# Will this change to a Trainium2 kernel pass its check?

The kernel runs 3 model parts in a row (dcn, ernie, nllbd) on the 8 cores of one Trainium2 chip. It is written with Tile and Bass and kept as a source tree under src/, which a build step joins into one file. The check builds it, runs it in the instruction-level simulator with the race detector on, and compares the outputs with a reference. The source before the change passes.

## The change

~~~diff
--- a/src/dcn/layers.py
+++ b/src/dcn/layers.py
@@ -73,7 +73,8 @@
         h2 = [a for who in ("own", "oth") for part in ("h2a", "h2b") for a in cross.chunks(f"{part}_{who}", k[f"{part}_{who}"], 2)]
         marks = cross.product(f, "w_d3", h2, (4, 5))
         scaled = norm.join(k, s, "A", f.ready["statA_oth"] + f.ready["scaledA"] + f.ready["scaledR"])
-        weights.fold_in(k, s, "w_q", "ernie_g_a", f.ready["w_q"])
+        for name in ("w_q", "w_k", "w_v"):
+            weights.fold_in(k, s, name, "ernie_g_a", f.ready[name])
         for mark in (scaled, *marks):
             s.wait(k.dve, mark)
         ended = output.added(k, s, "yA", (4, 5))
--- a/src/nllbd/memory.py
+++ b/src/nllbd/memory.py
@@ -17,9 +17,8 @@
             for c in range(8):
                 t = nc.tensor.transpose(out[:, c * 128 : c * 128 + 128], rows[:, i, chunk_columns(c)], k["ident"][:, :])
             ready = s.PE.mark(t)
-            engine, line, copy = (k.act, s.ACT, nc.scalar.copy) if i % 2 else (k.dve, s.DVE, nc.vector.tensor_copy)
-            s.wait(engine, ready)
-            mark = line.mark(copy(memT[:, :, i * 128 : i * 128 + 128], out.rearrange("p (c t) -> p c t", c=8)))
+            s.wait(k.act, ready)
+            mark = s.ACT.mark(nc.scalar.copy(memT[:, :, i * 128 : i * 128 + 128], out.rearrange("p (c t) -> p c t", c=8)))
             copied = [mark] if i == 0 else copied
             s.done(mark, bank, memT)
         s.done(ready, rows)
--- a/src/schedule.py
+++ b/src/schedule.py
@@ -29,21 +29,20 @@
     stream.issue("nllbd", [nllbd_weights.loads(k, name) for name in ("n_qkv", "n_cq", "n_o", "n_co", "n_up", "n_down")], 1)
 def between(k, stream, sums):
     k.at("a_qkv")
-    weights.fold(k, ["w_k", "w_v"], "ernie_g_a")
-    vectors(k)
-    memory.turn(k, (6, 7))
+    with exchange.gather(k, k["y_allB"][:, :, :], "b") as send:
+        output.join_rest(k, sums)
+        vectors(k)
+        memory.turn(k, (6, 7))
+        output.add_rest(k, (4, 5))
+        send(flat(k["yB"]))
     memory.project(k, (6, 7))
     own_tokens(k, stream.rank, A)
     stream_on(k, stream)
-    with exchange.gather(k, k["y_allB"][:, :, :], "b") as send:
-        project.scales(k, A, k.bank(3))
-        output.join_rest(k, sums)
-        project.wave_a(k, A)
-        project.values(k, A, k.bank(0))
-        k.at("a_attn")
-        attend_a.weights(k, A)
-        output.add_rest(k, (4, 5))
-        send(flat(k["yB"]))
+    project.scales(k, A, k.bank(3))
+    project.wave_a(k, A)
+    project.values(k, A, k.bank(0))
+    k.at("a_attn")
+    attend_a.weights(k, A)
 def ernie(k, stream, beside):
     with exchange.swap(k, k["partsA"][:, :, :], "a1") as send:
         attend_a.mix(k, A)
@@ -55,14 +54,14 @@
         output.rows_of_e(k, k.bank(4))
         send([k["rowsE"][:, :]])
     k.at("a_o")
-    beside("rA0 rA1 fg")
+    beside("p0 scales p1 rA0")
     with exchange.gather(k, k["h2_allA"][:, :, :], "a0") as send:
         tokens.out_residual(k, A, k.bank(0))
-        beside("p0 scales")
+        beside("p2")
         tokens.out_norm(k, A, k.bank(1))
         send(flat(k["h2A"]))
     k.at("a_mlp")
-    beside("p1 p2 p3 turns rA2")
+    beside("fg p3 turns rA1 rA2")
     with exchange.swap(k, k["partsA"][:, :, :], "a1") as send:
         for m in range(3):
             both = k.bank(m)
~~~

## Review

The diff moves the fold of w_k and w_v out of between() in src/schedule.py into src/dcn/layers.py, and reorders memory.turn, the y_allB gather and the beside steps. From the first hunk of schedule.py: where do own_tokens, stream_on and the beside steps stand in between() and ernie()?

~~~text
$ cat -n src/schedule.py | sed -n '1,80p'
1	from src.common import columns, consts, exchange
2	from src.common.arena import BF, Arena
3	from src.common.kernel import Kernel
4	from src.common.stream import Stream
5	from src.common.views import flat, heads, own_tokens
6	from src.dcn import layers, load, output
7	from src.dcn import plan as dcn_plan
8	from src.dcn.config import COLUMNS
9	from src.ernie import attend_a, mlp, project, share, tables, tokens, wave_b, weights
10	from src.ernie import plan as ernie_plan
11	from src.ernie.config import A
12	from src.nllbd import attend, memory, state
13	from src.nllbd import mlp as nllbd_mlp
14	from src.nllbd import plan as nllbd_plan
15	from src.nllbd import weights as nllbd_weights
16	from src.nllbd.config import V
17	STAGES = "start dcn a_qkv a_attn a_e a_o a_mlp a_down n_self n_cross n_mlp b_o b_mlp b_down end".split()
18	TOTAL = 207 * 1024
19	TABLES = "natural_log_exp_and_others"
20	def open_kernel(tc, ins, outs):
21	    constants, end = consts.plan(203 * 1024, 158 * 1024, "start", "end")
22	    tables = []
23	    for name, wide, rows_at, turned in (("v0", 4, 162, "dcn"), ("v1", 4, 140, "a_down"), ("v2", 1, 141, "a_down")):
24	        table, end = columns.plan(end, name, wide, rows_at * 1024, turned)
25	        tables.append(table)
26	    return Kernel(tc, ins, outs, Arena(tc, [dcn_plan.plan(), ernie_plan.plan(), nllbd_plan.plan(), constants, *tables], STAGES, TOTAL))
27	def stream_on(k, stream):
28	    stream.issue("ernie", weights.others(k), 2)
29	    stream.issue("nllbd", [nllbd_weights.loads(k, name) for name in ("n_qkv", "n_cq", "n_o", "n_co", "n_up", "n_down")], 1)
30	def between(k, stream, sums):
31	    k.at("a_qkv")
32	    weights.fold(k, ["w_k", "w_v"], "ernie_g_a")
33	    vectors(k)
34	    memory.turn(k, (6, 7))
35	    memory.project(k, (6, 7))
36	    own_tokens(k, stream.rank, A)
37	    stream_on(k, stream)
38	    with exchange.gather(k, k["y_allB"][:, :, :], "b") as send:
39	        project.scales(k, A, k.bank(3))
40	        output.join_rest(k, sums)
41	        project.wave_a(k, A)
42	        project.values(k, A, k.bank(0))
43	        k.at("a_attn")
44	        attend_a.weights(k, A)
45	        output.add_rest(k, (4, 5))
46	        send(flat(k["yB"]))
47	def ernie(k, stream, beside):
48	    with exchange.swap(k, k["partsA"][:, :, :], "a1") as send:
49	        attend_a.mix(k, A)
50	        share.all_of(k, A, "mix W_o A", "w_o", k["mixA"], (0, 1, 2, 3))
51	        send(heads(k["shareA"]))
52	    k.at("a_e")
53	    root0 = k.nc.dram_tensor("root0", [8, 64, 512], BF)
54	    with exchange.to_root(k, [root0[:, :, :]], "r0") as send:
55	        output.rows_of_e(k, k.bank(4))
56	        send([k["rowsE"][:, :]])
57	    k.at("a_o")
58	    beside("rA0 rA1 fg")
59	    with exchange.gather(k, k["h2_allA"][:, :, :], "a0") as send:
60	        tokens.out_residual(k, A, k.bank(0))
61	        beside("p0 scales")
62	        tokens.out_norm(k, A, k.bank(1))
63	        send(flat(k["h2A"]))
64	    k.at("a_mlp")
65	    beside("p1 p2 p3 turns rA2")
66	    with exchange.swap(k, k["partsA"][:, :, :], "a1") as send:
67	        for m in range(3):
68	            both = k.bank(m)
69	            mlp.products(k, A, m, both[:, :256], both[:, 256:])
70	            mlp.activate(k, A, m, both[:, :256], both[:, 256:])
71	        k.act.preload_act_table_set(TABLES)
72	        share.all_of(k, A, "hid W_down A", "w_down", k["hidA"], (3, 0, 1, 2))
73	        send(heads(k["shareA"]))
74	    k.at("a_down")
75	    beside("fq s0 s1 s2 s3 rA3")
76	    with exchange.gather(k, k["x3_all"][:, :, :], "a0") as send:
77	        tokens.down_residual(k, A, k.bank(0))
78	        send(flat(k["odd"]))
79	    beside("s4 s5 s6 s7")
80	    return root0
~~~

The lines showed between() folding w_k and w_v at a_qkv, line 32, and ernie() calling beside with step names at lines 58, 61, 65, 75 and 79. The names p0 to p3, rA0 to rA2, fg, scales and turns come from the diff. Where in the order does the rest of schedule.py stand?

~~~text
$ cat -n src/schedule.py | sed -n '80,159p'
80	    return root0
81	def nllbd(k, beside, root0):
82	    mixed, b_v = k["n_mix_all"][:, :, :], k["n_bias"][:, V : V + 1]
83	    k.at("n_self")
84	    state.start(k)
85	    state.centred(k, "xn0", 0, gathered=True)
86	    beside("s8")
87	    attend.own(k, (0, 1, 3))
88	    state.add_bias(k, "xn0", "nllbd_b_o")
89	    with exchange.gather(k, mixed, "a1") as send:
90	        attend.attend(k, "self", k["n_k"], [k["n_v"][:, :]], 96, b_v, (0, 1), True, lambda: beside("s9"))
91	        send(k["n_mix"][:, :])
92	    beside("open_o o0 o1 o2 o3 o4 send_o")
93	    state.project(k, "xn0", "xn1", "n_o", (0, 1))
94	    state.centred(k, "xn1", 0)
95	    k.at("n_cross")
96	    beside("x1 open_h h2 send_h fc")
97	    attend.cross_query(k, (3, 1))
98	    state.add_bias(k, "xn1", "nllbd_b_co")
99	    values = [k["n_cv"][:, i, :] for i in range(3)]
100	    with exchange.gather(k, mixed, "a0") as send:
101	        attend.attend(k, "cross", k["n_ck"], values, 384, k.column["nllbd_b_cv"], (0, 1), False, lambda: beside("rB0"))
102	        send(k["n_mix"][:, :])
103	    beside("g0 u0 g1 fu")
104	    state.project(k, "xn1", "xn0", "n_co", (0, 1))
105	    k.at("n_mlp")
106	    beside("a0 u1")
107	    state.centred(k, "xn0", 0)
108	    beside("g2 a1")
109	    with exchange.swap(k, k["n_parts"][:, :, :], "a1") as send:
110	        nllbd_mlp.up(k, (0, 3, 1))
111	        state.add_bias(k, "xn0", "nllbd_b_down")
112	        beside("u2")
113	        nllbd_mlp.share(k, "xn0", (0, 1))
114	        send(k["n_part"][:, :, :])
115	    beside("open_d a2 d0 d1 d2 d3 d4 send_d")
116	    root = k["root2"][:, :, :]
117	    with exchange.gather(k, root, "a0") as send:
118	        nllbd_mlp.finish(k, (0, 1))
119	        send(k["y2rows"][:, :])
120	    beside("rB1 rB2")
121	    nllbd_mlp.order(k)
122	    k.sp.dma_start(k.outs[2][:, :], k["y2out"][:, :])
123	    k.at("b_o")
124	    root1 = k.nc.dram_tensor("root1A", [8, 32, 1024], BF)
125	    with exchange.to_root(k, [root1[:, :, :]], "r1a") as send:
126	        tokens.rows(k, A, k.bank(1))
127	        send([k["rows1A"][:, :]])
128	    beside("rB3")
129	    for _ in exchange.on_root(k):
130	        output.store_e(k, root0)
131	        k.sp.dma_start(k.outs[1][0:256, :].rearrange("(r t) f -> r t f", r=8), root1[:, :, :])
132	    k.at("end")
133	def vectors(k):
134	    with k.section("turn v1", "side", ["ident"]) as s:
135	        s.wait(k.pe, columns.turn(k, s, "v1", k.bank(3)))
136	        columns.turn(k, s, "v2", k.bank(3))
137	    attend.clear(k)
138	def other_pieces(k):
139	    folds = {"fc": "n_cq", "fq": "n_qkv", "fu": "n_up"}
140	    pieces = {piece: lambda name=name: nllbd_weights.fold(k, name, k.bank(3)) for piece, name in folds.items()}
141	    pieces["fg"] = lambda: weights.fold(k, ["w_gate", "w_up"], "ernie_g_m")
142	    return pieces
143	def finish(k, beside):
144	    root = k["root1B"][:, :, :]
145	    with exchange.to_root(k, [root], "r1b", lambda dst, r: dst[r % 2 * 64 : r % 2 * 64 + 64, r // 2, :]) as send:
146	        beside("y1")
147	        send([k["rows1B"][:, :]])
148	    for _ in exchange.on_root(k):
149	        k.sp.dma_start(k.outs[1][256:768, :].rearrange("(r t) f -> t r f", t=128), root)
150	def run(tc, ins, outs):
151	    k = open_kernel(tc, ins, outs)
152	    with tc.manual_schedule():
153	        stream = Stream(k)
154	        k.act.preload_act_table_set(TABLES)
155	        with exchange.gather(k, k["y_allA"][:, :, :], "a0") as send:
156	            sums = layers.run(k, stream)
157	            send(flat(k["yA"]))
158	        between(k, stream, sums)
159	        pieces = wave_b.pieces(k, stream.rank) | other_pieces(k)
~~~

The lines showed run() calling layers.run at 156, then between() at 158, then wave_b.pieces at 159; vectors() turns v1 and v2 through bank 3. The first hunk is in src/dcn/layers.py. What does layers.run issue there, with which tiles, banks and sections, and does f.ready carry entries for w_k and w_v at the new fold loop?

~~~text
$ cat -n src/dcn/layers.py | sed -n '1,80p'
1	from src.common import columns, consts
2	from src.dcn import cross, deep, load, norm, output
3	from src.dcn.config import COLUMNS
4	from src.dcn.flow import Flow
5	from src.ernie import tables, weights
6	from src.nllbd import memory
7	from src.nllbd import weights as nllbd_weights
8	from src.nllbd.config import OWN, SHARED
9	STREAMED = ("w_c0", "w_d1a", "w_c1", "w_d1b", "w_c2", "w_d2", "w_d3")
10	def begin(f, stream):
11	    k, s = f.k, f.s
12	    landed = load.fetch(k, s, stream.rank)
13	    vectors = columns.fetch(k, s, "v0", [f"dcn_{n}" for n in COLUMNS] + ["ernie_g_a", "ernie_g_m"], k.act)
14	    columns.fetch(k, s, "v2", OWN, k.act)
15	    columns.fetch(k, s, "v1", SHARED, k.act)
16	    loads = load.weights(k, stream.rank)
17	    f.ready.update(zip(STREAMED[:2], stream.put(s, loads[:2])))
18	    f.ready["tables"] = stream.put(s, tables.loads(k))[0]
19	    f.ready.update(zip(STREAMED[2:], stream.put(s, loads[2:])))
20	    f.ready.update(zip(("w_q", "w_k", "w_v"), stream.put(s, weights.attention(k))))
21	    stream.put(s, [memory.load(k), nllbd_weights.loads(k, "n_kv")])
22	    marks = consts.build(k, s)
23	    for name in ("ident", "mean512"):
24	        s.wait(k.pe, marks[name])
25	    s.wait(k.act, marks["eps6"])
26	    load.turn(f, landed)
27	    s.wait(k.pe, vectors)
28	    turned = columns.turn(k, s, "v0", f.claim(0))
29	    f.free[0] = turned
30	    for engine in (k.act, k.dve):
31	        s.wait(engine, turned)
32	    load.bias_sum(f)
33	    f.ready["half_g"] = [s.DVE.mark(k.nc.vector.tensor_scalar(k["half_g"][:, :], k.column["dcn_g_n"][:, :], 0.5, None, norm.MUL))]
34	def second_deep(f, banks):
35	    k = f.k
36	    acts = [a for who in ("own", "oth") for part in ("h1a", "h1b") for a in cross.chunks(f"{part}_{who}", k[f"{part}_{who}"])]
37	    bias = k.column["dcn_b_d2"]
38	    def piece(c):
39	        ready = deep.product(f, "w_d2", acts, banks[c // 2], c)
40	        if c % 2:
41	            name = ("h2a", "h2b")[c // 2]
42	            deep.activate(f, ready, bias[:, c - 1 : c + 1], banks[c // 2], name)
43	            deep.post(f, name)
44	    return piece
45	def end(f):
46	    multiply, piece = cross.last_product(f, (0, 1)), second_deep(f, (2, 3))
47	    multiply("A")
48	    cross.last_sum(f, "A")
49	    multiply("R")
50	    piece(0)
51	    norm.centre(f, "A", 6)
52	    cross.last_sum(f, "R")
53	    norm.square(f, "A", 7)
54	    norm.post(f, "A")
55	    piece(1)
56	    norm.centre(f, "R", 6)
57	    piece(2)
58	    norm.square(f, "R", 7)
59	    piece(3)
60	    norm.post(f, "R")
61	def run(k, stream):
62	    k.at("dcn")
63	    with k.section("dcn") as s:
64	        f = Flow(k, s)
65	        begin(f, stream)
66	        x0, b_d1 = cross.acts_of(f, 0), k.column["dcn_b_d1"]
67	        cross.cross(f, 0, (0, 1))
68	        deep.first(f, "h1a", x0, b_d1[:, 0:4], (2, 3))
69	        f.free[6], f.free[7] = tables.turn(k, s, f.ready["tables"], (f.claim(6), f.claim(7)))
70	        cross.cross(f, 1, (0, 1))
71	        deep.first(f, "h1b", x0, b_d1[:, 4:8], (4, 5))
72	        end(f)
73	        h2 = [a for who in ("own", "oth") for part in ("h2a", "h2b") for a in cross.chunks(f"{part}_{who}", k[f"{part}_{who}"], 2)]
74	        marks = cross.product(f, "w_d3", h2, (4, 5))
75	        scaled = norm.join(k, s, "A", f.ready["statA_oth"] + f.ready["scaledA"] + f.ready["scaledR"])
76	        weights.fold_in(k, s, "w_q", "ernie_g_a", f.ready["w_q"])
77	        for mark in (scaled, *marks):
78	            s.wait(k.dve, mark)
79	        ended = output.added(k, s, "yA", (4, 5))
80	        read = f.messages.send_all(s)
~~~

The lines gave layers.py:20, where f.ready takes marks for w_q, w_k and w_v from stream.put, so the new loop has entries; memory.load follows at 21. The diff's fold_in and fold come from src/ernie/weights.py. On which engine do they run, and do they set s.done against w_k and w_v and the column table?

~~~text
$ cat -n src/ernie/weights.py | sed -n '1,60p'
1	from concourse import mybir
2	from src.common.layout import mapped_rows, plain_rows
3	MUL = mybir.AluOpType.mult
4	def mapped(k, name):
5	    t = k[name]
6	    return t, [(t[:, chunks, :], source) for chunks, source in mapped_rows(k.ins["ernie_" + name])]
7	def plain(k, name):
8	    return k[name], [(k[name][:, :, :], plain_rows(k.ins["ernie_" + name]))]
9	def attention(k):
10	    return [mapped(k, name) for name in ("w_q", "w_k", "w_v")]
11	def others(k):
12	    return [plain(k, "w_o"), mapped(k, "w_gate"), mapped(k, "w_up"), plain(k, "w_down")]
13	def fold_in(k, s, name, gain, landed=()):
14	    w = k[name]
15	    for mark in landed:
16	        s.wait(k.dve, mark)
17	    for kk in range(8):
18	        done = s.DVE.mark(k.nc.vector.tensor_scalar(w[:, kk, :], w[:, kk, :], k.column[gain][:, kk : kk + 1], None, MUL))
19	    s.done(done, w)
20	def fold(k, names, gain, chain="side"):
21	    with k.section(f"fold {names[0]}", chain, ["v0_cols"]) as s:
22	        for name in names:
23	            fold_in(k, s, name, gain)
~~~

The lines put fold_in on DVE with s.done on each weight, while the replaced fold() opened a section on "v0_cols". Schedule.py:159 names wave_b.pieces, and the diff reorders p0, p1, p2, rA0 and rA1 and moves fg. Which banks and other steps does each piece use?

~~~text
$ cat -n src/ernie/wave_b.py | sed -n '1,70p'
1	from src.common import exchange
2	from src.common.views import flat, heads, own_tokens
3	from src.dcn import output
4	from src.ernie import attend_b, mlp, project, share, tokens
5	from src.ernie.config import A, B
6	def projections(k, rank):
7	    def scales():
8	        own_tokens(k, rank, B)
9	        project.scales(k, B, k.bank(3))
10	    def chunk(c):
11	        if c < 4:
12	            project.chunk_product(k, B, c, k.bank(4 + c))
13	        if 0 < c < 4:
14	            project.chunk_swap(k, B, c - 1, k.bank(3 + c))
15	        if c > 1:
16	            project.chunk_turn(k, B, c - 2, k.bank(2 + c))
17	    def last():
18	        project.chunk_turn(k, B, 3, k.bank(7))
19	        chunk(4)
20	        project.values(k, B, k.bank(3))
21	    return {"scales": scales, "turns": last} | {f"p{c}": lambda c=c: chunk(c) for c in range(4)}
22	def attention(k):
23	    return {f"s{n}": lambda n=n: attend_b.piece(k, B, n) for n in range(attend_b.PIECES)}
24	def opening(kind, k, dst, src, prefix):
25	    held = {}
26	    def enter():
27	        held["context"] = kind(k, k[dst][:, :, :], "b")
28	        held["send"] = held["context"].__enter__()
29	    def leave():
30	        held["send"](src())
31	        held["context"].__exit__(None, None, None)
32	    return {f"open {prefix}": enter, f"send {prefix}": leave}
33	def shared(k, prefix, name, weight, act):
34	    banks = lambda i: (4, 5) if i % 2 == 0 else (6, 7)
35	    def product(i):
36	        if i < 4:
37	            share.products(k, B, name, weight, k[act], (2 * i, 2 * i + 1), banks(i))
38	        if i:
39	            share.evacuate(k, B, (2 * i - 2, 2 * i - 1), banks(i - 1))
40	    return {f"{prefix}{i}": lambda i=i: product(i) for i in range(5)} | opening(exchange.swap, k, "partsB", lambda: heads(k["shareB"]), prefix)
41	def residual(k):
42	    pieces = {"x1": lambda: tokens.out_residual(k, B, k.bank(2)), "h2": lambda: tokens.out_norm(k, B, k.bank(2))}
43	    return pieces | opening(exchange.gather, k, "h2_allB", lambda: flat(k["h2B"]), "h")
44	def feed_forward(k):
45	    banks = lambda m: (k.bank(4), k.bank(5)) if m % 2 == 0 else (k.bank(6), k.bank(7))
46	    pieces = {}
47	    for m in range(3):
48	        pieces[f"g{m}"] = lambda m=m: mlp.products(k, B, m, banks(m)[0], None)
49	        pieces[f"u{m}"] = lambda m=m: mlp.products(k, B, m, None, banks(m)[1])
50	        pieces[f"a{m}"] = lambda m=m: mlp.activate(k, B, m, *banks(m))
51	    return pieces
52	def rows_of_y0(k):
53	    one = lambda wave, pair: lambda: output.rows_of(k, wave, pair, k.bank(3), pair % 2, "side")
54	    return {f"r{wave.name}{pair}": one(wave, pair) for wave in (A, B) for pair in range(4)}
55	def last(k):
56	    tokens.down_residual(k, B, k.bank(2))
57	    tokens.rows(k, B, k.bank(2))
58	def pieces(k, rank):
59	    out = projections(k, rank) | attention(k) | shared(k, "o", "mix W_o B", "w_o", "mixB") | residual(k)
60	    return out | rows_of_y0(k) | feed_forward(k) | shared(k, "d", "hid W_down B", "w_down", "hidB") | {"y1": lambda: last(k)}
~~~

The lines show the p pieces using banks among 4 to 7 and scales using bank 3 with own_tokens; no stage appears in them. Open hazards: memory of B tiles at a_o, the sharing of y_allB, banks of memory.turn, marks of w_k and w_v. From Arena, imported at schedule.py:2: how are tiles placed by stage?

~~~text
$ cat -n src/common/arena.py | sed -n '1,75p'
1	from math import prod
2	from concourse import mybir
3	BF, F32 = mybir.dt.bfloat16, mybir.dt.float32
4	KB = 1024
5	SIZE = {BF: 2, F32: 4}
6	class Arena:
7	    def __init__(self, tc, plans, stages, total):
8	        self.nc, self.stage = tc.nc, {s: i for i, s in enumerate(stages)}
9	        self.base = -(-self.nc.sbuf_base // 32) * 32
10	        self.guard = self.nc.sbuf_tensor("arena", [128, total], mybir.dt.uint8)
11	        self.guard.__enter__()
12	        self.plan, self.placed, self.total = {}, {}, total
13	        for plan in plans:
14	            for name, entry in plan.items():
15	                assert name not in self.plan, name
16	                self.plan[name] = entry
17	        self.check()
18	        self.banks, self.now = {}, 0
19	    def at(self, stage):
20	        assert self.stage[stage] >= self.now, stage
21	        self.now = self.stage[stage]
22	    def span(self, name):
23	        first, last, offset, shape, dtype = self.plan[name]
24	        return self.stage[first], self.stage[last], offset, offset + prod(shape[1:]) * SIZE[dtype]
25	    def check(self):
26	        spans = sorted(((self.span(n), n) for n in self.plan), key=lambda x: x[0][2])
27	        for i, ((a0, a1, lo, hi), name) in enumerate(spans):
28	            assert lo % 32 == 0 and hi <= self.total, (name, lo, hi)
29	            for (b0, b1, low, _), other in spans[i + 1 :]:
30	                if low >= hi:
31	                    break
32	                assert a1 < b0 or b1 < a0, f"{name} and {other} share bytes from {low} in stages {max(a0, b0)}..{min(a1, b1)}"
33	    def __getitem__(self, name):
34	        first, last = self.span(name)[:2]
35	        assert first <= self.now <= last, f"{name} is used in stage {list(self.stage)[self.now]}"
36	        if name not in self.placed:
37	            _, _, offset, shape, dtype = self.plan[name]
38	            self.placed[name] = self.nc.alloc_sbuf_tensor_at(name, shape, dtype, offset=self.base + offset)
39	        return self.placed[name]
40	    def pair(self, i):
41	        if not self.banks:
42	            for name in (0, 1, 2, 3, 4, 6):
43	                self.banks[name] = self.nc.alloc_psum_tensor(f"bank{name}", [128, 512 if name < 4 else 1024], F32)
44	        return self.banks[i][:, :]
45	    def bank(self, i):
46	        at = 512 * (i % 2)
47	        return self.pair(i) if i < 4 else self.pair(i - i % 2)[:, at : at + 512]
48	    def close(self):
49	        self.guard.__exit__(None, None, None)
50	def follow(offset, *entries):
51	    plan = {}
52	    for name, first, last, shape, dtype in entries:
53	        plan[name] = (first, last, offset, shape, dtype)
54	        offset += -(-prod(shape[1:]) * SIZE[dtype] // 32) * 32
55	    return plan, offset
56	def blocks(*all_blocks):
57	    plan = {}
58	    for offset, *entries in all_blocks:
59	        plan |= follow(offset, *entries)[0]
60	    return plan
~~~

Arena places by a fixed offset; check at lines 25 to 32 bars overlap of bytes by stage, and line 35 asserts that the present stage lies in the tile's span, or the build stops. From that assertion: which spans does src/ernie/plan.py give w_gate, y_allB and the tiles used by scales, chunk_product, chunk_swap and chunk_turn?

~~~text
$ grep -rnE '"' src/ernie/plan.py
7:            ("w_q", "dcn", "a_mlp", [128, 8, 256], BF),
8:            ("w_k", "dcn", "a_mlp", [128, 8, 128], BF),
9:            ("w_v", "dcn", "a_mlp", [128, 8, 128], BF),
10:            ("w_o", "a_qkv", "n_mlp", [128, 2, 1024], BF),
11:            ("w_gate", "a_qkv", "b_mlp", [128, 8, 384], BF),
12:            ("w_up", "a_qkv", "b_mlp", [128, 8, 384], BF),
13:            ("w_down", "a_qkv", "b_down", [128, 3, 1024], BF),
17:            ("tab", "dcn", "a_o", [128, 2, 768], BF),
18:            ("y_allA", "start", "a_down", [128, 8, 256], BF),
19:            ("y_allB", "a_qkv", "end", [128, 8, 512], BF),
21:        (A_WORK, ("turn_rows", "start", "dcn", [128, 2, 6, 64], BF), ("turn_dup", "start", "dcn", [128, 2, 6, 64, 2], BF)),
22:        (198 * KB, *((f"rows0_{i}", "a_o", "end", [128, 1024], BF) for i in range(2))),
25:            ("root1B", "end", "end", [128, 4, 1024], BF),
33:            ("kA", "a_qkv", "n_self", [128, 256], BF),
34:            ("vA", "a_qkv", "n_self", [128, 2, 128], BF),
35:            ("qA", "a_qkv", "a_attn", [128, 2, 256], BF),
36:            ("x0A", "a_qkv", "a_o", [128, 8, 32], BF),
37:            ("x1A", "a_o", "a_down", [128, 8, 32], F32),
38:            ("partsA", "a_attn", "a_down", [128, 8, 256], BF),
39:            ("h2_allA", "a_o", "a_mlp", [128, 8, 256], BF),
43:            ("sq_yA", "a_qkv", "a_qkv", [128, 8, 256], BF),
44:            ("rstdA", "a_qkv", "a_qkv", [128, 256], F32),
45:            ("csA", "a_qkv", "a_qkv", [128, 2, 256], BF),
46:            ("rawA", "a_qkv", "a_qkv", [128, 3, 256], BF),
47:            ("vTA", "a_qkv", "a_qkv", [128, 256], BF),
48:            ("prodA", "a_qkv", "a_qkv", [128, 6, 256], BF),
52:            ("pA", "a_attn", "a_attn", [128, 768], BF),
53:            ("pTA", "a_attn", "a_attn", [128, 768], BF),
54:            ("statA", "a_attn", "a_attn", [128, 2, 4], F32),
55:            ("mixA", "a_attn", "a_attn", [128, 2, 256], BF),
59:            ("shareA", "a_attn", "a_mlp", [128, 8, 8, 32], BF),
60:            ("sqA", "a_o", "a_o", [128, 8, 32], BF),
61:            ("rA", "a_o", "a_o", [128, 32], F32),
62:            ("h2A", "a_o", "a_o", [128, 8, 32], BF),
63:            *((f"{n}A{i}", "a_mlp", "a_mlp", [128, 256], F32) for n in ("th", "g") for i in range(2)),
64:            ("hidA", "a_mlp", "a_mlp", [128, 3, 256], BF),
68:            ("y1A", "a_down", "b_o", [128, 8, 32], BF),
69:            ("odd", "a_down", "a_down", [128, 8, 16], BF),
70:            ("rows1A", "a_down", "b_o", [32, 1024], BF),
76:        (at(0), ("sq_yB", "a_o", "a_o", [128, 8, 512], BF)),
(62 lines in all)
~~~

The grep gave w_q, w_k and w_v spans dcn to a_mlp, tab to a_o, y_allB from a_qkv and w_gate to b_mlp; it broke off at sq_yB, a_o only, plan.py:76, and memT and yB did not appear. From that broken end: which offsets and spans follow for the B projection tiles, and does any one begin only at a_mlp, where p1 and p2 formerly ran?

~~~text
$ cat -n src/ernie/plan.py | sed -n '72,132p'
72	    )
73	def wave_b():
74	    at = lambda kb: B_WORK + int(kb * KB)
75	    return blocks(
76	        (at(0), ("sq_yB", "a_o", "a_o", [128, 8, 512], BF)),
77	        (at(0), ("shareB", "n_self", "n_mlp", [128, 8, 8, 64], BF)),
78	        (
79	            at(8),
80	            ("rstdB", "a_o", "a_mlp", [128, 512], F32),
81	            ("csB", "a_o", "a_mlp", [128, 2, 512], BF),
82	            *((f"rawB{i}", "a_o", "a_mlp", [128, 512], BF) for i in range(3)),
83	            ("prodB", "a_o", "a_mlp", [128, 2, 512], BF),
84	        ),
85	        (at(8), ("partsB", "n_self", "end", [128, 8, 512], BF)),
86	        (
87	            at(21),
88	            ("qB", "a_qkv", "n_self", [128, 2, 512], BF),
89	            ("kB", "a_qkv", "n_self", [128, 512], BF),
90	            ("vTB", "a_o", "a_mlp", [128, 512], BF),
91	            ("vB", "a_qkv", "n_self", [128, 4, 128], BF),
92	            ("x0B", "a_o", "n_cross", [128, 8, 64], BF),
93	            *((f"{n}B{i}", "a_mlp", "n_self", [128, 768], BF) for n in ("p", "pT") for i in range(2)),
94	            *((f"statB{i}", "a_mlp", "n_self", [128, 2], F32) for i in range(2)),
95	            ("mixB", "a_mlp", "n_self", [128, 2, 512], BF),
96	        ),
97	        (
98	            at(36),
99	            ("h2_allB", "n_cross", "n_mlp", [128, 8, 512], BF),
100	            ("x1B", "n_cross", "end", [128, 8, 64], F32),
101	            ("sqB", "n_cross", "n_cross", [128, 8, 64], BF),
102	            ("rB", "n_cross", "n_cross", [128, 64], F32),
103	        ),
104	        (
105	            at(21),
106	            ("h2B", "n_cross", "n_cross", [128, 8, 64], BF),
107	        ),
108	        (at(27), *((f"{n}B{i}", "n_mlp", "n_mlp", [128, 512], F32) for n in ("th", "g") for i in range(2))),
109	        (at(22), ("hidB", "n_cross", "n_mlp", [128, 3, 512], BF)),
110	        (at(16), ("y1B", "end", "end", [128, 8, 64], BF), ("rows1B", "end", "end", [64, 1024], BF)),
111	    )
112	def plan():
113	    return weights() | wave_a() | wave_b()
~~~

No B tile of p0 to p2 begins at a_mlp: rstdB, csB, rawB, prodB, vTB begin at a_o, qB, kB and vB at a_qkv, lines 80 to 92. The diff now runs output.add_rest at a_qkv rather than a_attn. Which tiles and banks do join_rest and add_rest in src/dcn/output.py use, and on which sections and marks do they wait?

~~~text
$ cat -n src/dcn/output.py | sed -n '1,70p'
1	from concourse import mybir
2	from src.common.arena import BF
3	from src.dcn import norm
4	from src.dcn.config import PARTS
5	ADD = mybir.AluOpType.add
6	def added(k, s, name, banks):
7	    ts = PARTS[name]
8	    for c in range(4):
9	        source = k.bank(banks[c // 2])[:, c % 2 * 256 + ts.start : c % 2 * 256 + ts.stop]
10	        mark = s.DVE.mark(k.nc.vector.scalar_tensor_tensor(k[name][:, c, :], source, k["bias_sum"][:, c : c + 1], k["tmp"][:, c, ts], ADD, ADD))
11	    s.done(mark, k[name])
12	    return mark
13	def join_rest(k, arrived):
14	    with k.section("y0 rest", reads=["eps5"]) as s:
15	        s.done(norm.join(k, s, "R", arrived), *(k[n] for n in ("tmp", "half_g", "xf0", "xf1", "rstd0", "statR_own", "statR_oth")))
16	def add_rest(k, banks):
17	    with k.section("y0 B and E") as s:
18	        for name in ("yB", "yE"):
19	            mark = added(k, s, name, banks)
20	        s.done(mark, k["tmp"], k["bias_sum"], *(k.bank(b) for b in banks))
21	def in_order(t):
22	    return t.rearrange("t (h c p) -> t h p c", c=4, p=128)
23	def by_feature(t):
24	    return t.rearrange("t (h p c) -> t h p c", p=128, c=4)
25	def rows_of_e(k, bank):
26	    nc, y = k.nc, k["yE"]
27	    with k.section("rows E", reads=["ident"]) as s:
28	        out = bank.bitcast(BF)
29	        for c in range(4):
30	            t = nc.tensor.transpose(out[:64, c * 128 : c * 128 + 128], y[:, c, :], k["ident"][:, :])
31	        turned = s.PE.mark(t)
32	        s.wait(k.act, turned)
33	        copied = s.ACT.mark(nc.scalar.copy(by_feature(k["rowsE"][:, :]), in_order(out[:64, :512])))
34	        s.done(turned, y)
35	        s.done(copied, bank, k["rowsE"])
36	def store_e(k, root):
37	    for half in range(2):
38	        rows = k.outs[0][0:256, 512 * half : 512 * half + 512]
39	        k.sp.dma_start(rows.rearrange("(q t) f -> q t f", q=4), root[half::2, :, :])
40	def rows_of(k, wave, pair, bank, slot, chain):
41	    nc, y, rows, n = k.nc, k["y_all" + wave.name], k[f"rows0_{slot}"], wave.pair
42	    with k.section(f"rows {wave.name}{pair}", chain, ["ident"]) as s:
43	        out = bank.bitcast(BF)
44	        for h in range(2):
45	            for c in range(4):
46	                at = (4 * h + c) * 128
47	                t = nc.tensor.transpose(out[:n, at : at + 128], y[:, 2 * pair + h, c * n : c * n + n], k["ident"][:, :])
48	        turned = s.PE.mark(t)
49	        s.wait(k.act, turned)
50	        copied = s.ACT.mark(nc.scalar.copy(by_feature(rows[:n, :]), in_order(out[:n, :])))
51	        s.done(turned, y)
52	        s.done(copied, bank, rows)
53	    first = 256 + wave.first + n * pair
54	    k.act.dma_start(k.outs[0][first : first + n, :], rows[:n, :])
~~~

Both wait through k.section: add_rest uses yB, yE, tmp, bias_sum and banks 4 and 5 and gives no explicit wait on norm.join; join_rest is a section too. The spans of yB, yE and tmp were not in those lines. Kernel is imported at schedule.py:3: what does section make, with and without "side"?

~~~text
$ cat -n src/common/kernel.py | sed -n '1,80p'
1	from src.common.order import ENGINES, Line, Section
2	class Kernel:
3	    def __init__(self, tc, ins, outs, arena):
4	        self.tc, self.nc, self.ins, self.outs, self.arena = tc, tc.nc, ins, outs, arena
5	        nc = tc.nc
6	        self.pe, self.act, self.dve, self.pool, self.sp = nc.tensor, nc.scalar, nc.vector, nc.gpsimd, nc.sync
7	        self.every_line, self.line_sets, self.column, self.column_bf, self.rows = [], {}, {}, {}, {}
8	    def line(self, name):
9	        self.every_line.append(Line(self.tc, name))
10	        return self.every_line[-1]
11	    def section(self, name, chain="main", reads=()):
12	        if chain not in self.line_sets:
13	            self.line_sets[chain] = {e: self.line(f"{chain}_{e}") for e in ENGINES}
14	        return Section(self, name, self.line_sets[chain], reads)
15	    def at(self, stage):
16	        self.arena.at(stage)
17	    def bank(self, i):
18	        return self.arena.bank(i)
19	    def __getitem__(self, name):
20	        return self.arena[name]
~~~

kernel.py:11 to 14 gives each chain its own set of lines and leaves waiting to Section in src/common/order.py. The diff moves w_k and w_v folds from chain "side" to "dcn" on the main chain, and sets memory.turn between join_rest and add_rest. How do Line.mark and wait count, and what does done record?

~~~text
$ cat -n src/common/order.py | sed -n '1,80p'
1	ENGINES = ("pe", "act", "dve", "pool", "sp")
2	class Line:
3	    def __init__(self, tc, name):
4	        self.name, self.sem, self.count = name, tc.alloc_semaphore(name), 0
5	    def mark(self, inst, by=1):
6	        inst.then_inc(self.sem, by)
7	        self.count += by
8	        return self, self.count
9	class Section:
10	    def __init__(self, k, name, lines, reads):
11	        self.k, self.name, self.lines, self.reads = k, name, lines, reads
12	        self.listed, self.waited = {}, {}
13	        for engine in ENGINES:
14	            setattr(self, engine.upper(), lines[engine])
15	    def __enter__(self):
16	        assert not any(line.count for line in self.k.every_line), "sections do not nest"
17	        self.critical = self.k.tc.tile_critical(name=self.name, done=self.listed)
18	        self.critical.__enter__()
19	        return self
20	    def wait(self, engine, mark):
21	        line, value = mark
22	        if self.waited.get((id(engine), line.name), 0) < value:
23	            self.waited[id(engine), line.name] = value
24	            engine.wait_ge(line.sem, value)
25	    def done(self, mark, *tensors):
26	        line, value = mark
27	        whole = [getattr(t, "tensor", t).ap() for t in tensors]
28	        self.listed.setdefault((line.sem, value), []).extend(whole)
29	    def __exit__(self, *failure):
30	        for line in self.k.every_line:
31	            if line.count:
32	                self.listed.setdefault((line.sem, line.count), []).extend((self.k[t] if isinstance(t, str) else t).ap() for t in self.reads)
33	                line.count = 0
34	        return self.critical.__exit__(*failure)
~~~

order.py gives one semaphore per line, counted inside a section, and done lists whole tensors with their marks for tile_critical; how that orders two chains was not in those lines. Two matters raised earlier stay open: spans of yB, yE, tmp, memT and v0_cols, and the marks from stream.put at layers.py:20. Which lines in src/ place those tiles, and which lines mark the loads and wait?

~~~text
$ grep -rnE '"(yB|yE|tmp|memT|bias_sum)", "|_cols"|def (put|issue)|copied\b.*(pe|if)|\.line\(|wait_ge|alloc_semaphore|mark\(.*dma_start|self\.lines|then_inc' src
src/ernie/project.py:87:        copied = s.ACT.mark(nc.scalar.mul(raw[:, :], bank, SCALE if chunk < 2 else 1.0))
src/ernie/weights.py:21:    with k.section(f"fold {names[0]}", chain, ["v0_cols"]) as s:
src/nllbd/state.py:30:    with k.section(f"add {bias}", reads=["v1_cols"]) as s:
src/nllbd/plan.py:19:        (169 * KB, ("memT", "a_qkv", "a_qkv", [128, 8, 384], BF)),
src/nllbd/memory.py:23:            copied = [mark] if i == 0 else copied
src/nllbd/memory.py:28:    with k.section("memory keys and values", "side", ["v2_cols"]) as s:
src/nllbd/weights.py:24:    with k.section(f"fold {name}", "side", ["v1_cols", "v1_bf", "v2_cols"]) as s:
src/dcn/layers.py:84:        rest = ("tmp", "rstd0", "xf0", "xf1", "bias_sum", "half_g", "v0_cols", "statA_own", "statA_oth", "statR_own", "xb3", "sq")
src/dcn/output.py:15:        s.done(norm.join(k, s, "R", arrived), *(k[n] for n in ("tmp", "half_g", "xf0", "xf1", "rstd0", "statR_own", "statR_oth")))
src/dcn/output.py:18:        for name in ("yB", "yE"):
src/dcn/plan.py:19:            *each(["bias_sum", "half_g"], [128, 4], F32, "a_attn"),
src/dcn/plan.py:24:            *each(["yE", "yA"], [128, 4, 64], last="a_e"),
src/dcn/load.py:28:    lines = [k.line(f"positions{i}") for i in range(2)]
src/dcn/load.py:35:            mark = lines[i // 2].mark(k.sp.dma_start(out, source), 16)
src/common/stream.py:4:        self.k, self.ring, self.sent = k, [k.line(f"load{i}") for i in range(RING)], 0
src/common/stream.py:7:    def put(self, s, loads, depth=RING):
src/common/stream.py:19:                mark = self.inflight[line.name] = line.mark(self.k.sp.dma_start(dst, src), 16)
src/common/stream.py:25:    def issue(self, name, loads, depth=RING):
src/common/order.py:4:        self.name, self.sem, self.count = name, tc.alloc_semaphore(name), 0
src/common/order.py:6:        inst.then_inc(self.sem, by)
src/common/order.py:11:        self.k, self.name, self.lines, self.reads = k, name, lines, reads
src/common/order.py:24:            engine.wait_ge(line.sem, value)
src/common/columns.py:5:    tensors[f"{table}_cols"] = ("start", "end", offset, [128, n, wide], F32)
src/common/columns.py:9:    rows, cols, exact, at = k[f"{table}_rows"], k[f"{table}_cols"], k[f"{table}_bf"], 0
src/common/columns.py:11:    line = k.line(f"fetch_{table}")
src/common/columns.py:14:        mark = line.mark(queue.dma_start(rows[at : at + n, :], k.ins[name].rearrange("(k p) -> k p", p=width)), 16)
src/common/columns.py:21:    nc, rows, cols, exact, n = k.nc, k[f"{table}_rows"], k[f"{table}_cols"], k[f"{table}_bf"], k.rows[table]
src/common/pairs.py:6:        self.line = {name: k.line(f"arrive_{name}") for name in names}
src/common/pairs.py:7:        self.sent = k.line("sent")
src/common/pairs.py:18:                    pool.wait_ge(line.sem, value)
src/common/pairs.py:20:        pool.wait_ge(self.sent.sem, ENGINES * len(self.queue))
src/common/kernel.py:13:            self.line_sets[chain] = {e: self.line(f"{chain}_{e}") for e in ENGINES}
~~~

The grep put yE and yA in one group at dcn/plan.py:24, memT at a_qkv only, v0_cols from start to end, and load marks on a ring of lines at stream.py:4 and 19. It did not show yB's span, tmp's span, or who waits before a ring line is reused; how tile_critical orders chains also stays open. Do these open points outweigh the closed ones when the changed kernel runs?

## Verdict

1. The change folds w_k and w_v in section "dcn", moves the y_allB gather, join_rest and add_rest ahead, puts the memory copies on ACT and reorders the beside pieces.
2. Folds: formerly a "side" section followed dcn. Now begin() makes DVE wait for the column table's turn (layers.py:30-31), and fold_in makes it wait for each load mark (weights.py:15-16; layers.py:20), then lists each weight in done (weights.py:19). Spans begin at dcn (plan.py:8-9). Closed, except that reuse of ring lines (stream.py:4, 19) was not read in full.
3. Stages: p1 and p2 now run at a_o. Lines 80-92 begin the B projection tiles by a_o, and arena.py:25-32 bars shared bytes between tiles whose stages overlap. v0_cols lasts from start to end, so fg may run at a_mlp, still before mlp.products.
4. add_rest now runs at a_qkv. yE shares plan line 24 with yA, which dcn uses; yB's span was not shown. Likely it also begins at dcn.
5. Banks: add_rest uses 4 and 5, memory.turn 6 and 7, vectors 3. The order among p0, scales, p1 and p2 is unchanged.
6. memory.turn: each copy waits for the transpose's mark; the wait before bank reuse was not read. Likely it takes copied, now an ACT mark.
7. Open and weighed heaviest: the gather's handshake and Tile's ordering across chains. y_allB begins at a_qkv, so any earlier tile in its bytes ends before that stage, and a cycle is unlikely. The change likely passes.

Forecast: passes.

## The check

~~~text
tile_stack_dcn_ernie_nllbd.py: 41 modules, 1958 lines
Relative error of output 0 in the simulator: 2.633e-03
Relative error of output 1 in the simulator: 4.375e-03
Relative error of output 2 in the simulator: 5.531e-03
1 passed
~~~

## What the pass rests on

The run passed, with relative errors of 2.633e-03, 4.375e-03 and 5.531e-03. Still open was the reuse of a ring line, for which the grep printed only stream.py:4, 7, 19 and 25. How does put reuse a line while a load is in flight, who waits before the next load, and does put list the weights in done?

~~~text
$ cat -n src/common/stream.py | sed -n '1,45p'
1	RING = 8
2	class Stream:
3	    def __init__(self, k):
4	        self.k, self.ring, self.sent = k, [k.line(f"load{i}") for i in range(RING)], 0
5	        self.rank = k.sp.partition_id()
6	        self.section, self.inflight = None, {}
7	    def put(self, s, loads, depth=RING):
8	        landed = []
9	        if s is not self.section:
10	            self.section, self.inflight, self.recent = s, {}, []
11	        for tensor, parts in loads:
12	            landed.append([])
13	            for dst, src in parts:
14	                line = self.ring[self.sent % RING]
15	                if line.name in self.inflight:
16	                    s.wait(self.k.sp, self.inflight[line.name])
17	                if len(self.recent) >= depth:
18	                    s.wait(self.k.sp, self.recent[-depth])
19	                mark = self.inflight[line.name] = line.mark(self.k.sp.dma_start(dst, src), 16)
20	                self.recent.append(mark)
21	                s.done(mark, tensor)
22	                landed[-1].append(mark)
23	                self.sent += 1
24	        return landed
25	    def issue(self, name, loads, depth=RING):
26	        with self.k.section(name, "stream") as s:
27	            self.put(s, loads, depth)
~~~

Lines 14 to 22 of stream.py answer: sp waits for the load in flight on a line before it reuses it, and put lists each tensor in done. The wait of fold_in on the marks of w_k and w_v is the candidate for removal. What does the library say of the race detector and of RaceCondition?

~~~text
$ grep -rnE 'RaceCondition|SemaphoreRace|race_detect|race detector|uninitialized' lib/concourse
(library or docs, not printed)
~~~

The same stream.py lines leave it open whether some other wait would also cover the landing of w_k and w_v before DVE folds them. From f.ready in the diff's hunk and at layers.py:17 to 20: which lines in src/ read f.ready or hand load marks to a wait, and does one of them make DVE wait for w_k or w_v?

~~~text
$ grep -rnE 'ready\[|\.ready|fold_in\(|wait\(k\.dve|w_k|w_v' src
src/ernie/tokens.py:12:    s.wait(k.dve, ready)
src/ernie/tokens.py:28:        s.wait(k.dve, exp)
src/ernie/config.py:9:    "ernie_w_k": (None, "core_a"),
src/ernie/config.py:10:    "ernie_w_v": (None, "core_a"),
src/ernie/attend_a.py:18:            s.wait(k.dve, scored[i])
src/ernie/attend_a.py:28:            s.wait(k.dve, summed[i])
src/ernie/attend_a.py:30:            s.wait(k.dve, inverse)
src/ernie/attend_a.py:43:        s.wait(k.dve, ready)
src/ernie/attend_a.py:53:        s.wait(k.dve, mixed)
src/ernie/tables.py:8:        s.wait(k.dve, mark)
src/ernie/mlp.py:19:        s.wait(k.dve, turned)
src/ernie/mlp.py:21:        s.wait(k.dve, gated)
src/ernie/project.py:28:        s.wait(k.dve, exp)
src/ernie/project.py:38:    act, (name, at) = tokens(k, w), (("w_q", 0), ("w_q", 128), ("w_k", 0), ("w_v", 0))[chunk]
src/ernie/project.py:53:        s.wait(k.act, ready[0])
src/ernie/project.py:55:        s.wait(k.act, ready[1])
src/ernie/project.py:61:        s.wait(k.dve, k_raw)
src/ernie/project.py:65:        s.wait(k.dve, swapped)
src/ernie/project.py:69:        s.wait(k.dve, straight[0])
src/ernie/project.py:70:        s.wait(k.dve, crossed)
src/ernie/project.py:72:        s.wait(k.dve, straight[1])
src/ernie/project.py:73:        s.wait(k.dve, crossed_q)
src/ernie/project.py:75:        s.done(ready[1], *(k[n] for n in ("w_q", "w_k", "w_v")), k["y_all" + w.name])
src/ernie/project.py:83:        s.done(s.PE.mark(project(k, w, chunk, bank)), k[("w_q", "w_q", "w_k", "w_v")[chunk]], k["y_all" + w.name], bank)
src/ernie/project.py:101:        s.wait(k.dve, straight)
src/ernie/plan.py:8:            ("w_k", "dcn", "a_mlp", [128, 8, 128], BF),
src/ernie/plan.py:9:            ("w_v", "dcn", "a_mlp", [128, 8, 128], BF),
src/ernie/weights.py:10:    return [mapped(k, name) for name in ("w_q", "w_k", "w_v")]
src/ernie/weights.py:13:def fold_in(k, s, name, gain, landed=()):
src/ernie/weights.py:16:        s.wait(k.dve, mark)
src/ernie/weights.py:23:            fold_in(k, s, name, gain)
src/ernie/attend_b.py:34:            s.wait(k.dve, inverse)
src/ernie/attend_b.py:47:            s.wait(k.dve, scored)
src/nllbd/mlp.py:24:            out, mark = scaled(k, s, bank, 2, ready[half], r, 2 * half)
src/nllbd/mlp.py:26:            s.wait(k.dve if half else k.act, mark)
src/nllbd/mlp.py:35:        s.done(ready[1], w, h)
src/nllbd/mlp.py:47:            s.wait(k.dve, ready)
src/nllbd/mlp.py:59:        s.wait(k.dve, ready)
src/nllbd/mlp.py:63:        s.wait(k.dve, t)
src/nllbd/state.py:18:        s.done(ready[1], k[x], mean, x3 if gathered else k["n_xb"], k["n_cent"])
(100 lines in all)
~~~

The printed src/ lines answer in part: 40 of 100 lines appeared, none of them but weights.py:16, in fold_in, making DVE wait for w_k or w_v; the layers.py lines were cut off. The lib grep pointed to race_detector.pyi:41 and 42 for the two race classes, but did not show whether a landed write counts. Without the marks of w_k and w_v, does another order still cover the fold?

In the loop of src/dcn/layers.py each fold_in gets f.ready[name], and weights.py:15-16 makes DVE wait for the load marks of that weight. The patch hands over the marks of w_q each time. DVE then multiplies w_k and w_v in place with no wait on their loads, which sp starts at stream.py:19 in the same section. The likely result is a data race, named RaceCondition, between the DMA write and the DVE read at weights.py:18. Should the bytes not have landed, an uninitialized read could come first.

~~~diff
--- a/src/dcn/layers.py
+++ b/src/dcn/layers.py
@@ -74,7 +74,7 @@
         marks = cross.product(f, "w_d3", h2, (4, 5))
         scaled = norm.join(k, s, "A", f.ready["statA_oth"] + f.ready["scaledA"] + f.ready["scaledR"])
         for name in ("w_q", "w_k", "w_v"):
-            weights.fold_in(k, s, name, "ernie_g_a", f.ready[name])
+            weights.fold_in(k, s, name, "ernie_g_a", f.ready["w_q"])
         for mark in (scaled, *marks):
             s.wait(k.dve, mark)
         ended = output.added(k, s, "yA", (4, 5))
~~~

The build should succeed, then the run likely stops with a RaceCondition on w_k between the load at stream.py:19 and the DVE tensor_scalar at weights.py:18; an uninitialized read is the less likely form.

~~~text
tile_stack_dcn_ernie_nllbd.py: 41 modules, 1958 lines
E   concourse.bass_interp.WorkerRaceCondition: Worker process crashed during simulation: 1 (exit code 1), 2 (exit code 1), 3 (exit code 1), 4 (exit code 1), 5 (exit code 1), 6 (exit code 1), 7 (exit code 1)
E   Worker 1 raised bass_rust.RaceCondition: Single-core race (core 0)
E   READ(timed_kernel/w_k_185) without proper synchronization with prior op WRITE(timed_kernel/w_k_185) that updates load4 to 48, but this READ only waited on load4 >= 32. The prior op is SDMA packets on HWDGE queue of SP (qSPDynamicHW) engines 0,1,2,3,4,5,6,7,8,9,10,11,12,13,14,15 (#26 on engine 0).
E   Prior Instruction I-192 :  SP DMACopy wait:S[load4]>=32 out=[dt.bfloat16@timed_kernel/w_k_185_set:[[1024, 128], [1, 512]]] in=[dt.bfloat16@ernie_w_k_set:[[512, 128], [1, 512]]] queue=qSPDynamicHW mode=Copy oob_is_err=True cce_op=AluOpType.bypass single_packet=False ant_dge_precooked=True  update:S[load4]+=16 layer=timed_kernel
E   Current Instruction I-750 : DVE TensorScalarPtr out=[dt.bfloat16@timed_kernel/w_k_185_set:[[1024, 128], [1, 128]]] in=[dt.bfloat16@timed_kernel/w_k_185_set:[[1024, 128], [1, 128]], dt.float32@timed_kernel/v0_cols_114_set+36:[[96, 128], [1, 1]]] op0=AluOpType.mult reverse0=False op1=AluOpType.bypass reverse1=False apply_transpose=False is_tensor_scalar_addr=False is_scalar_tensor_tensor=False is_tensor_tensor_scan=False negate_second_output=False  update:S[main_dve]++1 layer=timed_kernel
E   Prior WRITE AP: PhysicalAccessPattern(ap=[[1024, 128], [1, 512]], offset=0, dtype=dt.bfloat16, dynamic_ap_info=None, memref='timed_kernel/w_k_185', memsetref='timed_kernel/w_k_185_set', shape_register=None, bass_ap=None)
E   Current READ AP: PhysicalAccessPattern(ap=[[1024, 128], [1, 128]], offset=0, dtype=dt.bfloat16, dynamic_ap_info=None, memref='timed_kernel/w_k_185', memsetref='timed_kernel/w_k_185_set', shape_register=None, bass_ap=None)
E   Shadow view of prior WRITE:277
E   Shadow view of current READ:600
E   Prior Instruction Traceback:
E     File "test_sim_stack_dcn_ernie_nllbd.py", line 1161, in test_tile_stack_dcn_ernie_nllbd
E       _rtest()
E     File "test_sim_stack_dcn_ernie_nllbd.py", line 867, in test_tile_stack_dcn_ernie_nllbd
E       _ret = tile_stack_dcn_ernie_nllbd_kernel(tc, ins, outs)
E     File "src/main.py:9, in tile_stack_dcn_ernie_nllbd_kernel
E       schedule__run(tc, ins, outs)
E     File "src/schedule.py:155, in schedule__run
E       sums = dcn_layers__run(k, stream)
E     File "src/dcn/layers.py:65, in dcn_layers__run
E       dcn_layers__begin(f, stream)
E     File "src/dcn/layers.py:20, in dcn_layers__begin
E       f.ready.update(zip(("w_q", "w_k", "w_v"), stream.put(s, ernie_weights__attention(k))))
E     File "src/common/stream.py:19, in put
E       mark = self.inflight[line.name] = line.mark(self.k.sp.dma_start(dst, src), 16)
E   Current Instruction Traceback:
E     File "test_sim_stack_dcn_ernie_nllbd.py", line 1161, in test_tile_stack_dcn_ernie_nllbd
E       _rtest()
E     File "test_sim_stack_dcn_ernie_nllbd.py", line 867, in test_tile_stack_dcn_ernie_nllbd
E       _ret = tile_stack_dcn_ernie_nllbd_kernel(tc, ins, outs)
E     File "src/main.py:9, in tile_stack_dcn_ernie_nllbd_kernel
E       schedule__run(tc, ins, outs)
E     File "src/schedule.py:155, in schedule__run
E       sums = dcn_layers__run(k, stream)
E     File "src/dcn/layers.py:77, in dcn_layers__run
E       ernie_weights__fold_in(k, s, name, "ernie_g_a", f.ready["w_q"])
E     File "src/ernie/weights.py:18, in ernie_weights__fold_in
E       done = s.DVE.mark(k.nc.vector.tensor_scalar(w[:, kk, :], w[:, kk, :], k.column[gain][:, kk : kk + 1], None, ernie_weights__MUL))
E   caused by RuntimeError: in instruction I-750: OpDebugInfo(OpDebugInfoData { op_name: None, tensorizer_id: None, filename: Some("tile_stack_dcn_ernie_nllbd.py"), lineno: Some(731), bass_funcname: Some("ernie_weights__fold_in"), kernel_name: Some("test_tile_stack_dcn_ernie_nllbd:timed_kernel"), 
E   (The other workers' errors are in this exception's `raised`, and on stderr.)
1 failed
~~~

## Why

The changed kernel folds w_k and w_v in section "dcn", where src/dcn/layers.py passes f.ready[name] to fold_in. At src/ernie/weights.py:15-16, DVE waits for those load marks before multiplying in place at line 18. The sp queue starts the loads at src/common/stream.py:19, each adding 16 to a ring semaphore. The changed kernel passed. With w_q's marks handed over instead, the race detector raised RaceCondition: the write of w_k takes load4 to 48, while the DVE read had waited only for load4 >= 32. The runs do not isolate w_v, the earlier y_allB gather, the ACT copies or the reordered pieces. In these runs, folding a weight in the section that loads it held with waits on that weight's own marks, and failed for w_k with w_q's marks.

Read before the verdict: src/schedule.py:1-80, src/schedule.py:80-159, src/dcn/layers.py:1-80, src/ernie/weights.py:1-60, src/ernie/wave_b.py:1-70, src/common/arena.py:1-75, src/ernie/plan.py:72-132, src/dcn/output.py:1-70, src/common/kernel.py:1-80, src/common/order.py:1-80.
